# Will this change to a Trainium2 kernel pass its check?

The kernel runs 3 model parts in a row (unet, mamba780, pythia1b) on the 8 cores of one Trainium2 chip. It is written with Tile and Bass and kept as a source tree under src/, which a build step joins into one file. The check builds it, runs it in the instruction-level simulator with the race detector on, and compares the outputs with a reference. The source before the change passes.

## The change

~~~diff
--- a/src/pythia/attention.py
+++ b/src/pythia/attention.py
@@ -1,13 +1,12 @@
 from src.common.kernel import ACT, ALU, AXIS, BF
 from src.common.stream import RING, TURN, ring
-from src.pythia.config import HEAD, PAST, TOK
+from src.pythia.config import PAST, SCALE, TOK
 from src.pythia.plan import L_VP
 def scores(k, bank_t, bank):
-    s, pe, v, ap, dv = k.sb, k.pe, k.dve, k.sem("pa.pe"), k.sem("pa.dv")
-    qk = s["qk"]
-    v.wait_ge(k.sem("pq.dv"), 4)
-    v.tensor_tensor(s["prod"][:], qk[:, 0], qk[:, 1], ALU.mult).then_inc(dv, 1)
-    pe.wait_ge(k.sem("pq.dv"), 4)
+    s, pe, v, ap, dv, qk = k.sb, k.pe, k.dve, k.sem("pa.pe"), k.sem("pa.dv"), k.sb["qk"]
+    v.wait_ge(k.sem("pq.dv"), 3)
+    v.scalar_tensor_tensor(s["prod"][:], qk[:, 0], SCALE, qk[:, 1], ALU.mult, ALU.mult).then_inc(dv, 1)
+    pe.wait_ge(k.sem("pq.dv"), 3)
     pe.wait_ge(k.sem("pk.ac"), 6)
     for b in range(TOK):
         for m in range(2):
@@ -25,29 +24,39 @@
     v.wait_ge(ap, 2)
     v.tensor_reduce(mx[:, 0:1], bank[0:TOK, 0 : PAST + 1], AXIS.X, ALU.max, negate=True).then_inc(dv, 1)
     a.wait_ge(dv, 3)
-    a.activation(s["pe1"][:], bank[0:TOK, 0 : PAST + 1], ACT.Exp, bias=mx[:, 0:1], accum_out=mx[:, 1:2]).then_inc(k.sem("pa.ac"), 1)
+    a.activation(s["pe1"][:, 0 : PAST + 1], bank[0:TOK, 0 : PAST + 1], ACT.Exp, bias=mx[:, 0:1], accum_out=mx[:, 1:2]).then_inc(k.sem("pa.ac"), 1)
     v.wait_ge(k.sem("pa.ac"), 1)
     v.reciprocal(mx[:, 2:3], mx[:, 1:2]).then_inc(dv, 1)
     v.wait_ge(dv, 4)
-    v.tensor_scalar(s["pn"][:, 0 : PAST + 1], s["pe1"][:], mx[:, 2:3], None, ALU.mult).then_inc(dv, 1)
-    v.tensor_scalar(s["dg24"][:], s["eye"][0:TOK, 0:TOK], s["pe1"][:, PAST : PAST + 1], mx[:, 2:3], ALU.mult, ALU.mult).then_inc(dv, 1)
-def mix(k, bank_p, bank):
+    eye = s["eye"][0:TOK, 0:TOK]
+    v.tensor_scalar(s["dg2"][:, 0], eye, mx[:, 2:3], None, ALU.mult).then_inc(dv, 1)
+    v.scalar_tensor_tensor(s["dg2"][:, 1], eye, mx[:, 2:3], s["pe1"][:, PAST : PAST + 1].to_broadcast([TOK, TOK]), ALU.mult, ALU.mult).then_inc(dv, 1)
+def turn(k, bank_p, bank_d):
     s, pe, v, ap, dv = k.sb, k.pe, k.dve, k.sem("pa.pe"), k.sem("pa.dv")
-    pe.wait_ge(dv, 5)
-    pe.transpose(bank_p[:].bitcast(BF)[:, 0:TOK], s["pn"][:, 0:PAST], s["eye_bf"][0:TOK, 0:TOK]).then_inc(ap, 1)
+    pe.wait_ge(k.sem("pa.ac"), 1)
+    pe.transpose(bank_p[:].bitcast(BF)[:, 0:TOK], s["pe1"][:, 0:PAST], s["eye_bf"][0:TOK, 0:TOK]).then_inc(ap, 1)
     v.wait_ge(ap, 3)
     v.tensor_copy(s["pT"][:], bank_p[:].bitcast(BF)[:, 0:TOK]).then_inc(dv, 1)
     pe.wait_ge(dv, 6)
-    pe.wait_ge(k.sem("pq.ac"), 1)
-    for m in range(2):
-        pe.matmul(bank[:, TOK * m : TOK * m + TOK], s["vn"][:, 128 * m : 128 * m + 128], s["dg24"][:], start=(m == 0), stop=False, skip_group_check=True)
+    pe.matmul(bank_d[:, 0 : 2 * TOK], s["ones_f"][0:TOK, :], s["dg2"][:].rearrange("p i t -> p (i t)")).then_inc(ap, 1)
+    v.wait_ge(ap, 4)
+    v.tensor_copy(s["rp"][:].rearrange("p i t -> p (i t)"), bank_d[:, 0 : 2 * TOK]).then_inc(dv, 1)
+    v.wait_ge(dv, 8)
+    v.wait_ge(k.sem("pq.dv"), 4)
+    v.tensor_tensor(s["vT"][:], s["vT"][:], s["rp"][:, 1].unsqueeze(1).to_broadcast([128, 2, TOK]), ALU.mult).then_inc(dv, 1)
+def mix(k, bank):
+    s, pe, v, ap, dv = k.sb, k.pe, k.dve, k.sem("pa.pe"), k.sem("pa.dv")
     pe.wait_ge(dv, 7)
     pe.wait_ge(ring(k, L_VP), TURN * (L_VP // RING + 1))
     for m in range(2):
         for b in range(TOK):
             mm = pe.matmul(bank[:, TOK * m + b : TOK * m + b + 1], s["vp"][:, b, 128 * m : 128 * m + 128], s["pT"][:, b : b + 1],
-                           start=False, stop=(m * b == TOK - 1), skip_group_check=True)
+                           start=(m + b == 0), stop=(m * b == TOK - 1), skip_group_check=True)
     mm.then_inc(ap, 1)
-    v.wait_ge(ap, 4)
-    v.tensor_copy(s["mixT"][:].rearrange("p m t -> p (m t)"), bank[:, 0 : 2 * TOK]).then_inc(dv, 1)
+    v.wait_ge(ap, 5)
+    v.wait_ge(dv, 9)
+    src = bank[:, 0 : 2 * TOK].rearrange("p (m t) -> p m t", m=2)
+    v.tensor_tensor(s["prod"][:], src, s["rp"][:, 0].unsqueeze(1).to_broadcast([128, 2, TOK]), ALU.mult).then_inc(dv, 1)
+    v.wait_ge(dv, 10)
+    v.tensor_tensor(s["mixT"][:], s["prod"][:], s["vT"][:], ALU.add).then_inc(dv, 1)
 
--- a/src/pythia/config.py
+++ b/src/pythia/config.py
@@ -10,7 +10,7 @@
 SHARD |= {f"pythia1b_{x}": (EIGHT, None) for x in ("w_o", "w_down")}
 SHARD |= {f"pythia1b_{x}": (EIGHT,) for x in ("b_q", "b_k", "b_v", "b_o", "b_up", "b_down")}
 SHARD |= {f"pythia1b_{x}": (None, EIGHT, None, None) for x in ("k_past", "v_past")}
-ROWS = (("g_a", 16), ("b_a", 16), ("g_m", 16), ("b_m", 16), ("b_q", 2), ("b_k", 2), ("b_up", 8), ("b_o", 2), ("b_down", 2))
-G_A, B_A, G_M, B_M, B_Q, B_K, B_UP, B_O, B_DOWN, COS, SIN = 0, 16, 32, 48, 64, 66, 68, 76, 78, 80, 81
-NROWS = 82
+ROWS = (("g_a", 16), ("b_a", 16), ("g_m", 16), ("b_m", 16), ("b_q", 2), ("b_k", 2), ("b_up", 8), ("b_o", 2), ("b_down", 2), ("b_v", 2))
+G_A, B_A, G_M, B_M, B_Q, B_K, B_UP, B_O, B_DOWN, B_V, COS, SIN = 0, 16, 32, 48, 64, 66, 68, 76, 78, 80, 82, 83
+NROWS = 84
 
--- a/src/pythia/ffn.py
+++ b/src/pythia/ffn.py
@@ -2,15 +2,16 @@
 from src.common.stream import RING, TURN, ring
 from src.pythia.config import B_UP, CHUNKS, TOK, UP
 from src.pythia.plan import L_UP0, L_UP1
-def up(k, bank):
+def up(k, bank, blocks):
     s, pe = k.sb, k.pe
     pe.wait_ge(k.sem("pn.m"), 4)
     for load in (L_UP0, L_UP1):
         pe.wait_ge(ring(k, load), TURN * (load // RING + 1))
-    for j in range(UP):
+    for j in blocks:
         for ch in range(CHUNKS):
             mm = pe.matmul(bank[:, TOK * j : TOK * j + TOK], s["wup"][:, ch, 128 * j : 128 * j + 128], s["hm"][:, ch], start=(ch == 0), stop=(ch == 15))
-    mm.then_inc(k.sem("pf.pe"), 1)
+    if UP - 1 in blocks:
+        mm.then_inc(k.sem("pf.pe"), 1)
 def gelu(k, bank):
     s, v, a = k.sb, k.dve, k.act
     v.wait_ge(k.sem("pf.pe"), 1)
--- a/src/pythia/norm.py
+++ b/src/pythia/norm.py
@@ -1,10 +1,12 @@
 from src.common.kernel import ALU, BF
-from src.pythia.config import B_A, B_M, CHUNKS, EPS, G_A, G_M, OWN, TOK
+from src.pythia.config import CHUNKS, EPS, OWN, TOK
 def statistics(k):
     s, v, dv, st = k.sb, k.dve, k.sem("pn.dv"), k.sb["lnst"]
     v.wait_ge(k.sem("mo.r"), 32)
-    for i in range(4):
-        v.bn_stats(st[:, 6 * i : 6 * i + 6], s["xrow"][:, 512 * (i % 3) : 512 * (i % 3) + 512]).then_inc(dv, 1)
+    for i in range(3):
+        v.bn_stats(st[:, 6 * i : 6 * i + 6], s["xrow"][:, 512 * i : 512 * i + 512]).then_inc(dv, 1)
+    v.wait_ge(dv, 1)
+    v.tensor_copy(st[:, 18:24], st[:, 0:6]).then_inc(dv, 1)
     v.wait_ge(dv, 4)
     v.bn_aggr(s["lnmv"][:], st[:]).then_inc(dv, 1)
     v.wait_ge(dv, 5)
@@ -13,29 +15,26 @@
     k.pool.tensor_tensor(s["lnr"][:], s["lnr"][:], s["neghalf"][0:TOK, 0:1], ALU.pow).then_inc(k.sem("pn.pool"), 1)
     v.wait_ge(k.sem("pn.pool"), 1)
     v.tensor_scalar(s["xh"][:], s["xrow"][:], s["lnmv"][:, 0:1], s["lnr"][:, 0:1], ALU.subtract, ALU.mult).then_inc(dv, 1)
-def turn(k, bank_x, bank_h):
-    s, pe, a, tp, ac = k.sb, k.pe, k.act, k.sem("pn.pe"), k.sem("pn.ac")
-    eye = s["eye_bf"][0:TOK, 0:TOK]
-    for src, bank, sem, value in (("xrow", bank_x, "mo.r", 32), ("xh", bank_h, "pn.dv", 7)):
-        pe.wait_ge(k.sem(sem), value)
-        for ch in range(OWN):
-            mm = pe.transpose(bank[:].bitcast(BF)[:, TOK * ch : TOK * ch + TOK], s[src][:, 128 * ch : 128 * ch + 128], eye)
-        mm.then_inc(tp, 1)
-    bx, bh = (b[:].bitcast(BF)[:, 0 : TOK * OWN].rearrange("p (c t) -> p c t", t=TOK) for b in (bank_x, bank_h))
-    a.wait_ge(tp, 1)
-    a.copy(s["xT"][:, 0:OWN], bx).then_inc(ac, 1)
-    a.copy(s["xT"][:, OWN:CHUNKS], bx[:, 0 : CHUNKS - OWN]).then_inc(ac, 1)
-    a.wait_ge(tp, 2)
-    a.copy(s["xhT"][:], bh).then_inc(ac, 1)
-def affine(k):
-    s = k.sb
-    for eng, out, tmp, gain, bias, sem in ((k.dve, "ha", "pt1", G_A, B_A, "pn.h"), (k.pool, "hm", "pt2", G_M, B_M, "pn.m")):
-        h, t, done = s[out], s[tmp], k.sem(sem)
-        eng.wait_ge(k.sem("pn.ac"), 3)
-        for n, (a, b) in enumerate(((0, OWN), (OWN, CHUNKS))):
-            shape = [128, b - a, TOK]
-            g, c = (s["pcol"][:, x + a : x + b].unsqueeze(2).to_broadcast(shape) for x in (gain, bias))
-            eng.tensor_tensor(t[:, a:b], s["xhT"][:, 0 : b - a], g, ALU.mult).then_inc(done, 1)
-            eng.wait_ge(done, 2 * n + 1)
-            eng.tensor_tensor(h[:, a:b], t[:, a:b], c, ALU.add).then_inc(done, 1)
+def turn(k, src, bank, sem, value):
+    k.pe.wait_ge(k.sem(sem), value)
+    for ch in range(OWN):
+        mm = k.pe.transpose(bank[:].bitcast(BF)[:, TOK * ch : TOK * ch + TOK], k.sb[src][:, 128 * ch : 128 * ch + 128], k.sb["eye_bf"][0:TOK, 0:TOK])
+    mm.then_inc(k.sem("pn.pe"), 1)
+def chunks(bank):
+    return bank[:].bitcast(BF)[:, 0 : TOK * OWN].rearrange("p (c t) -> p c t", t=TOK)
+def affine(k, i, out, bank):
+    s, v, done = k.sb, k.dve, k.sem(("pn.h", "pn.m")[i])
+    x, t, h = chunks(bank), s["pt1"], s[out]
+    v.wait_ge(k.sem("pg.dv"), 4)
+    v.wait_ge(k.sem("pn.pe"), 1)
+    if i:
+        v.wait_ge(k.sem("pn.h"), 4)
+    for n, (a, b) in enumerate(((0, OWN), (OWN, CHUNKS))):
+        v.tensor_tensor(t[:, a:b], x[:, 0 : b - a], s["pgain"][:, 2 * i, a:b], ALU.mult).then_inc(done, 1)
+        v.wait_ge(done, 2 * n + 1)
+        v.tensor_tensor(h[:, a:b], t[:, a:b], s["pgain"][:, 2 * i + 1, a:b], ALU.add).then_inc(done, 1)
+def residual(k, bank):
+    k.act.wait_ge(k.sem("pn.pe"), 2)
+    k.act.copy(k.sb["xT"][:, 0:OWN], chunks(bank))
+    k.act.copy(k.sb["xT"][:, OWN:CHUNKS], chunks(bank)[:, 0 : CHUNKS - OWN]).then_inc(k.sem("pn.ac"), 1)
 
--- a/src/pythia/output.py
+++ b/src/pythia/output.py
@@ -9,19 +9,20 @@
 def partial(k, bank):
     s, pe = k.sb, k.pe
     pe.wait_ge(k.sem("po.dv"), 1)
-    pe.wait_ge(k.sem("pn.ac"), 2)
+    pe.wait_ge(k.sem("pn.ac"), 1)
     pe.matmul(bank[:, 0 : TOK * CHUNKS], s["eye8"][:], s["xT"][:].rearrange("p c t -> p (c t)"), start=True, stop=False, skip_group_check=True)
-    for load in (L_DN0, L_DN1, L_PO):
+    pe.wait_ge(ring(k, L_PO), TURN * (L_PO // RING + 1))
+    pe.wait_ge(k.sem("pa.dv"), 11)
+    for o in range(CHUNKS):
+        for m in range(2):
+            pe.matmul(bank[:, TOK * o : TOK * o + TOK], s["pwo"][:, m, 128 * o : 128 * o + 128], s["mixT"][:, m], start=False, stop=False, skip_group_check=True)
+    for load in (L_DN0, L_DN1):
         pe.wait_ge(ring(k, load), TURN * (load // RING + 1))
     pe.wait_ge(k.sem("pf.ac"), 1)
     for o in range(CHUNKS):
         for j in range(UP):
-            pe.matmul(bank[:, TOK * o : TOK * o + TOK], s["wdown"][:, j, 128 * o : 128 * o + 128], s["hid"][:, j], start=False, stop=False, skip_group_check=True)
-    pe.wait_ge(k.sem("pa.dv"), 8)
-    for o in range(CHUNKS):
-        for m in range(2):
-            mm = pe.matmul(bank[:, TOK * o : TOK * o + TOK], s["pwo"][:, m, 128 * o : 128 * o + 128], s["mixT"][:, m], start=False,
-                           stop=(m == 1), skip_group_check=True)
+            mm = pe.matmul(bank[:, TOK * o : TOK * o + TOK], s["wdown"][:, j, 128 * o : 128 * o + 128], s["hid"][:, j], start=False,
+                           stop=(j == UP - 1), skip_group_check=True)
     mm.then_inc(k.sem("po.pe"), 1)
 def send(k, bank):
     s, v, p, dv = k.sb, k.dve, k.pool, k.sem("po.dv")
--- a/src/pythia/plan.py
+++ b/src/pythia/plan.py
@@ -7,12 +7,12 @@
 PLAN += pack("MA", 0, [("kp", (P, TOK, HEAD), BF)])
 PLAN += pack("UW", 0, [("wup", (P, CHUNKS, 128 * UP), BF)])
 PLAN += [("wdown", (P, UP, 2048), BF, "MW", 0), ("pwo", (P, 2, 2048), BF, "MW", 32768)]
-PLAN += pack("SPARE", 4352, [("prow", (NROWS, 128), BF), ("bvrow", (1, HEAD), BF), ("pcol", (P, NROWS), F32), ("rot", (64, 64), BF)])
+PLAN += pack("SPARE", 4352, [("prow", (NROWS, 128), BF), ("pcol", (P, NROWS), F32), ("rot", (64, 64), BF)])
 PLAN += pack("UA", 2560, [("xrow", (TOK, 128 * OWN), BF)])
 PLAN += pack("UA", 6400, [
-    ("xh", (TOK, 128 * OWN), BF), ("xhT", (P, OWN, TOK), BF), ("xT", (P, CHUNKS, TOK), BF), ("ha", (P, CHUNKS, TOK), BF), ("hm", (P, CHUNKS, TOK), BF),
-    ("pt1", (P, CHUNKS, TOK), F32), ("pt2", (P, CHUNKS, TOK), F32), ("qk", (P, 2, 2, TOK), BF), ("prod", (P, 2, TOK), F32), ("vn", (TOK, HEAD), BF),
-    ("sS", (P, TOK), F32), ("pe1", (TOK, 129), F32), ("pn", (TOK, 130), BF), ("pT", (P, TOK), BF), ("dg24", (TOK, TOK), BF), ("mixT", (P, 2, TOK), BF),
+    ("xh", (TOK, 128 * OWN), BF), ("xT", (P, CHUNKS, TOK), BF), ("ha", (P, CHUNKS, TOK), BF), ("hm", (P, CHUNKS, TOK), BF), ("pgain", (P, 4, CHUNKS, TOK), BF),
+    ("pt1", (P, CHUNKS, TOK), BF), ("qk", (P, 2, 2, TOK), BF), ("vT", (P, 2, TOK), F32), ("prod", (P, 2, TOK), F32), ("sS", (P, TOK), F32),
+    ("pe1", (TOK, 130), BF), ("pT", (P, TOK), BF), ("dg2", (TOK, 2, TOK), F32), ("rp", (P, 2, TOK), F32), ("mixT", (P, 2, TOK), BF),
     ("upb", (P, UP, TOK), F32), ("hid", (P, UP, TOK), BF), ("eye8", (P, 128), BF)])
 PLAN += pack("MA", 7680, [("rv", (P, 8, 2 * TOK), F32), ("y2row", (TOK, 2048), BF), ("po", (P, CHUNKS, TOK), F32), ("ysl", (P, 2, TOK), F32),
                           ("y2s", (TOK, HEAD), BF), ("lnst", (TOK, 24), F32), ("lnmv", (TOK, 2), F32), ("lnr", (TOK, 1), F32), ("smx", (TOK, 4), F32)])
--- a/src/pythia/prep.py
+++ b/src/pythia/prep.py
@@ -1,8 +1,8 @@
-from src.common.kernel import ALU, BF
+from src.common.kernel import ACT, ALU, BF
 from src.common.stream import RING, TURN, ring
-from src.pythia.config import COS, NROWS, ROT, ROWS, SIN, TOK
+from src.pythia.config import CHUNKS, COS, NROWS, ROT, ROWS, SCALE, SIN, TOK
 from src.pythia.plan import L_KP
-NVEC = len(ROWS) + 5
+NVEC = len(ROWS) + 4
 def dmas(k):
     s, ld, ins = k.sb, k.sem("pp.ld"), k.ins
     at = 0
@@ -12,7 +12,6 @@
     for row, name in ((COS, "cos"), (SIN, "sin")):
         for half in (0, ROT):
             k.act.dma_start(out=s["prow"][row : row + 1, half : half + ROT], in_=ins[f"pythia1b_{name}"]).then_inc(ld, 16)
-    k.act.dma_start(out=s["bvrow"][:], in_=ins["pythia1b_b_v"].unsqueeze(0)).then_inc(ld, 16)
 def columns(k, bank):
     s, pe, v, dv = k.sb, k.pe, k.dve, k.sem("pp.dv")
     b, eye, rot = bank[:].bitcast(BF), s["eye"], s["rot"]
@@ -38,5 +37,9 @@
             mm = pe.transpose(bank[:, 128 * i : 128 * i + 128], s["kp"][:, b0 + i, 128 * m : 128 * m + 128], s["eye_bf"][:])
         mm.then_inc(kp, 1)
         a.wait_ge(kp, g + 1)
-        a.copy(s["kT"][:, m, b0 : b0 + 8].rearrange("p b s -> p (b s)"), bank).then_inc(ka, 1)
+        a.activation(s["kT"][:, m, b0 : b0 + 8].rearrange("p b s -> p (b s)"), bank, ACT.Copy, scale=SCALE).then_inc(ka, 1)
+def gains(k):
+    for i in range(4):
+        src = k.sb["pcol"][:, CHUNKS * i : CHUNKS * i + CHUNKS].unsqueeze(2).to_broadcast([128, CHUNKS, TOK])
+        k.dve.tensor_copy(k.sb["pgain"][:, i], src).then_inc(k.sem("pg.dv"), 1)
 
--- a/src/pythia/qkv.py
+++ b/src/pythia/qkv.py
@@ -1,36 +1,29 @@
 from src.common.kernel import ALU
 from src.common.stream import RING, TURN, ring
-from src.pythia.config import B_K, B_Q, CHUNKS, HEAD, ROT, SCALE, TOK
+from src.pythia.config import B_K, B_Q, B_V, CHUNKS, ROT, TOK
 from src.pythia.plan import L_K, L_Q, L_V
-def project(k, bank, bank_v):
-    s, pe, qp = k.sb, k.pe, k.sem("pq.pe")
+WEIGHTS = (("pwq", L_Q), ("pwk", L_K), ("pwv", L_V))
+def project(k, i, bank):
+    s, pe = k.sb, k.pe
+    w, load = WEIGHTS[i]
     pe.wait_ge(k.sem("pn.h"), 4)
-    for i, (w, load) in enumerate((("pwq", L_Q), ("pwk", L_K))):
-        pe.wait_ge(ring(k, load), TURN * (load // RING + 1))
-        for m in range(2):
-            at = TOK * (2 * i + m)
-            for ch in range(CHUNKS):
-                mm = pe.matmul(bank[i][:, TOK * m : TOK * m + TOK], s[w][:, ch, 128 * m : 128 * m + 128], s["ha"][:, ch], start=(ch == 0), stop=(ch == 15))
-        mm.then_inc(qp, 1)
-    pe.wait_ge(ring(k, L_V), TURN * (L_V // RING + 1))
-    for ch in range(CHUNKS):
-        pe.matmul(bank_v[0:TOK, 0:HEAD], s["ha"][:, ch], s["pwv"][:, ch], start=(ch == 0), stop=False)
-    pe.matmul(bank_v[0:TOK, 0:HEAD], s["ones_bf"][0:1, 0:TOK], s["bvrow"][:], start=False, stop=True).then_inc(qp, 1)
-def finish(k, bank, bank_v, bank_r):
-    s, v, pe, a, qp, dv = k.sb, k.dve, k.pe, k.act, k.sem("pq.pe"), k.sem("pq.dv")
+    pe.wait_ge(ring(k, load), TURN * (load // RING + 1))
+    for m in range(2):
+        for ch in range(CHUNKS):
+            mm = pe.matmul(bank[:, TOK * m : TOK * m + TOK], s[w][:, ch, 128 * m : 128 * m + 128], s["ha"][:, ch], start=(ch == 0), stop=(ch == 15))
+    mm.then_inc(k.sem("pq.pe"), 1)
+def finish(k, banks, bank_r):
+    s, v, pe, qp, dv = k.sb, k.dve, k.pe, k.sem("pq.pe"), k.sem("pq.dv")
     qk = s["qk"]
-    for i, col in enumerate((B_Q, B_K)):
+    def biased(out, i, col):
         v.wait_ge(qp, 1 + i)
         bias = s["pcol"][:, col : col + 2].unsqueeze(2).to_broadcast([128, 2, TOK])
-        src = bank[i][:, 0 : 2 * TOK].rearrange("p (m t) -> p m t", m=2)
-        v.tensor_tensor(qk[:, i], src, bias, ALU.add).then_inc(dv, 1)
-        if i == 0:
-            v.wait_ge(dv, 1)
-            v.tensor_scalar(qk[:, 0], qk[:, 0], SCALE, None, ALU.mult).then_inc(dv, 1)
-    pe.wait_ge(dv, 3)
+        return v.tensor_tensor(out, banks[i][:, 0 : 2 * TOK].rearrange("p (m t) -> p m t", m=2), bias, ALU.add)
+    biased(qk[:, 0], 0, B_Q).then_inc(dv, 1)
+    biased(qk[:, 1], 1, B_K).then_inc(dv, 1)
+    pe.wait_ge(dv, 2)
     pe.matmul(bank_r[0 : 2 * ROT, 0 : 2 * TOK], s["rot"][:], qk[0 : 2 * ROT, :, 0, :]).then_inc(qp, 1)
     v.wait_ge(qp, 4)
     v.tensor_copy(qk[0 : 2 * ROT, :, 0, :], bank_r[0 : 2 * ROT, 0 : 2 * TOK].rearrange("p (i t) -> p i t", i=2)).then_inc(dv, 1)
-    a.wait_ge(qp, 3)
-    a.copy(s["vn"][:], bank_v[0:TOK, 0:HEAD]).then_inc(k.sem("pq.ac"), 1)
+    biased(s["vT"][:], 2, B_V).then_inc(dv, 1)
 
--- a/src/schedule.py
+++ b/src/schedule.py
@@ -106,6 +106,7 @@
     k.pe.wait_ge(k.sem("mg.out"), 1)
     m_output.last24(k, b[4])
     m_output.hand_over(k)
+    p_prep.gains(k)
     gate.send(k)
     k.sp.wait_ge(k.sem("mo.r"), 32)
     stream.issue(k, pythia.L_DN1, weights[2:])
@@ -113,25 +114,31 @@
     on_rank0_wait(k, "un.rows", got)
 def pythia_layer(k, y1):
     b = k.ps
+    load_table(k, EXP)
     p_output.begin(k)
     p_norm.statistics(k)
-    p_norm.turn(k, b[0], b[3])
-    p_norm.affine(k)
-    p_qkv.project(k, (b[1], b[2]), b[6])
-    p_qkv.finish(k, (b[1], b[2]), b[6], b[0])
-    load_table(k, EXP)
-    p_attention.scores(k, b[3], b[5])
-    ffn.up(k, b[4])
+    p_norm.turn(k, "xh", b[3], "pn.dv", 7)
+    p_norm.affine(k, 0, "ha", b[3])
+    p_norm.affine(k, 1, "hm", b[3])
+    for i, bank in enumerate((b[1], b[2], b[6])):
+        p_qkv.project(k, i, bank)
+    p_qkv.finish(k, (b[1], b[2], b[6]), b[0])
+    p_attention.scores(k, b[4], b[5])
     p_attention.softmax(k, b[5])
+    ffn.up(k, b[7], range(0, 4))
+    p_attention.turn(k, b[0], b[3])
+    p_attention.mix(k, b[1])
+    ffn.up(k, b[7], range(4, 8))
     load_table(k, GELU)
-    ffn.gelu(k, b[4])
-    p_attention.mix(k, b[1], b[2])
-    p_output.partial(k, b[7])
+    ffn.gelu(k, b[7])
+    p_norm.turn(k, "xrow", b[4], "mo.r", 32)
+    p_norm.residual(k, b[4])
+    p_output.partial(k, b[6])
+    p_output.send(k, b[6])
     for c, bank in ((2, b[4]), (1, b[5]), (0, b[3])):
-        k.pe.wait_ge(k.sem("pf.dv"), 1)
+        k.pe.wait_ge(k.sem("pn.ac"), 1)
         m_output.project(k, c, bank)
     got = m_output.rows(k, y1)
-    p_output.send(k, b[7])
     on_rank0_wait(k, "mo.rows", got)
     k.sp.wait_ge(k.sem("mo.own"), 32)
 def store(k, i, rows):
~~~

## Review

The diff moves work between PSUM banks, adds the tile pgain inside the UA pack, and calls p_prep.gains before gate.send in src/schedule.py. This read of that file asks what runs before and after the inserted gains call.

~~~text
$ cat -n src/schedule.py | sed -n '64,143p'
64	    for x in range(2):
65	        m_conv.scale(k, x)
66	    for g, m in ((0, 1), (1, 2)):
67	        decay.fades(k, g, (b[7], b[0])[g % 2])
68	        proj.channels(k, b[3 + m], 384 + 128 * m)
69	    for x in (3, 4):
70	        m_conv.scale(k, x)
71	    for g, tiles in ((2, (0, 1)), (3, (2,)), (4, (3, 4))):
72	        decay.fades(k, g, (b[7], b[0])[g % 2])
73	        for x in tiles:
74	            m_conv.taps(k, x)
75	    load_table(k, SILU)
76	    for x in range(5):
77	        m_conv.activate(k, x)
78	    proj.gate(k, b[6], 2, "mn.dv", 2)
79	    ssd.link(k, b[7])
80	    ssd.turn(k)
81	    proj.gate(k, b[1], 1, "mc.ac", 1)
82	    m_output.residual24(k, b[0])
83	    m_output.residual(k, b[3])
84	    weights = pythia.last(k)
85	    ssd.values(k)
86	    proj.gate(k, b[2], 0, "mc.ac", 2)
87	    k.sp.wait_ge(k.sem("mo.xp"), 1)
88	    k.sp.wait_ge(k.sem("mj.pe"), 9)
89	    stream.issue(k, pythia.L_PO, weights[0:2])
90	    gate.silu(k, 2, b[6])
91	    ssd.states(k, b[7], b[0])
92	    for i, bank in ((1, b[1]), (0, b[2])):
93	        gate.silu(k, i, bank)
94	    ssd.inside(k, 2, b[4])
95	    ssd.carried(k, 2, b[7])
96	    gate.gate(k, 2, b[4])
97	    ssd.inside(k, 1, b[5])
98	    ssd.carried_pe(k, 1, b[0])
99	    ssd.inside(k, 0, b[3])
100	    gate.turn(k, 2, b[6])
101	    ssd.carried_dve(k, 1, b[0])
102	    gate.send24(k)
103	    for c, bank, out in ((1, b[5], b[1]), (0, b[3], b[2])):
104	        gate.gate(k, c, bank)
105	        gate.turn(k, c, out)
106	    k.pe.wait_ge(k.sem("mg.out"), 1)
107	    m_output.last24(k, b[4])
108	    m_output.hand_over(k)
109	    gate.send(k)
110	    k.sp.wait_ge(k.sem("mo.r"), 32)
111	    stream.issue(k, pythia.L_DN1, weights[2:])
112	    k.sp.wait_ge(k.sem("un.own"), 16)
113	    on_rank0_wait(k, "un.rows", got)
114	def pythia_layer(k, y1):
115	    b = k.ps
116	    p_output.begin(k)
117	    p_norm.statistics(k)
118	    p_norm.turn(k, b[0], b[3])
119	    p_norm.affine(k)
120	    p_qkv.project(k, (b[1], b[2]), b[6])
121	    p_qkv.finish(k, (b[1], b[2]), b[6], b[0])
122	    load_table(k, EXP)
123	    p_attention.scores(k, b[3], b[5])
124	    ffn.up(k, b[4])
125	    p_attention.softmax(k, b[5])
126	    load_table(k, GELU)
127	    ffn.gelu(k, b[4])
128	    p_attention.mix(k, b[1], b[2])
129	    p_output.partial(k, b[7])
130	    for c, bank in ((2, b[4]), (1, b[5]), (0, b[3])):
131	        k.pe.wait_ge(k.sem("pf.dv"), 1)
132	        m_output.project(k, c, bank)
133	    got = m_output.rows(k, y1)
134	    p_output.send(k, b[7])
135	    on_rank0_wait(k, "mo.rows", got)
136	    k.sp.wait_ge(k.sem("mo.own"), 32)
137	def store(k, i, rows):
138	    with k.tc.If(k.nc.sync.partition_id() == 0):
139	        k.nc.sync.dma_start(out=k.outs[i], in_=rows[:, :])
140	def run(k):
141	    arena.place(k, unet.PLAN)
142	    arena.place(k, mamba.PLAN)
143	    arena.place(k, pythia.PLAN)
~~~

Line 108 hands over and line 109 sends the gate, so the new gains call writes pgain between them, while the Mamba layer still runs. The Pythia plan places pgain in the pack UA. This grep asks which other plan lines place tiles in UA, MA, SPARE or MW, and where pack and place stand.

~~~text
$ grep -rnE '"UA"|"MA"|"SPARE"|"MW"|def pack|def place|pgain|"pg\.dv"|pp\.dv|"pcol"' src
src/mamba/plan.py:8:PLAN += pack("MW", 0, [("win", (P, KC, WIDTH), BF)])
src/mamba/plan.py:12:PLAN += pack("UA", 6400, [
src/mamba/plan.py:15:PLAN += pack("UA", 19456, [("wcol", (P, 10), BF), ("sel", (P, 4, OUT_B), BF)])
src/mamba/plan.py:19:PLAN += pack("MA", 0, [("sq", (P, CHUNKS, 384), BF)])
src/mamba/plan.py:20:PLAN += pack("MA", 0, [("sz", (P, 3, MINE), BF), ("mg", (P, 3, MINE), BF), ("gT", (P, 3, 384), BF), ("gT24", (P, 3, 24), BF), ("sqj", (P, MINE), BF)])
src/mamba/plan.py:21:PLAN += pack("MA", 7680, [("Rb", (P, 384), F32), ("uS", (P, 5, 392), BF), ("valT", (P, 3, 384), BF), ("putT", (P, 384), BF), ("getT", (P, 384), BF)])
src/mamba/plan.py:22:PLAN += pack("MA", 16992, [
src/pythia/norm.py:37:            g, c = (s["pcol"][:, x + a : x + b].unsqueeze(2).to_broadcast(shape) for x in (gain, bias))
src/pythia/output.py:7:    b = k.sb["pcol"]
src/pythia/output.py:38:    bias = s["pcol"][:, B_O : B_O + 2].unsqueeze(2).to_broadcast([128, 2, TOK])
src/pythia/plan.py:7:PLAN += pack("MA", 0, [("kp", (P, TOK, HEAD), BF)])
src/pythia/plan.py:9:PLAN += [("wdown", (P, UP, 2048), BF, "MW", 0), ("pwo", (P, 2, 2048), BF, "MW", 32768)]
src/pythia/plan.py:10:PLAN += pack("SPARE", 4352, [("prow", (NROWS, 128), BF), ("bvrow", (1, HEAD), BF), ("pcol", (P, NROWS), F32), ("rot", (64, 64), BF)])
src/pythia/plan.py:11:PLAN += pack("UA", 2560, [("xrow", (TOK, 128 * OWN), BF)])
src/pythia/plan.py:12:PLAN += pack("UA", 6400, [
src/pythia/plan.py:17:PLAN += pack("MA", 7680, [("rv", (P, 8, 2 * TOK), F32), ("y2row", (TOK, 2048), BF), ("po", (P, CHUNKS, TOK), F32), ("ysl", (P, 2, TOK), F32),
src/pythia/ffn.py:17:    bias = s["pcol"][:, B_UP : B_UP + UP].unsqueeze(2).to_broadcast([128, UP, TOK])
src/pythia/qkv.py:24:        bias = s["pcol"][:, col : col + 2].unsqueeze(2).to_broadcast([128, 2, TOK])
src/pythia/prep.py:17:    s, pe, v, dv = k.sb, k.pe, k.dve, k.sem("pp.dv")
src/pythia/prep.py:22:    v.tensor_copy(s["pcol"][:], b[:, 0:NROWS]).then_inc(dv, 1)
src/pythia/prep.py:23:    cos, sin = s["pcol"][:, COS : COS + 1], s["pcol"][:, SIN : SIN + 1]
src/schedule.py:34:    k.pe.wait_ge(k.sem("pp.dv"), 1)
src/common/arena.py:10:def pack(region, byte, tensors):
src/common/arena.py:20:def place(k, plan):
src/unet/plan.py:7:    ("groups_f", (P, 512), F32, "UA", 14944),
src/unet/plan.py:18:    ("xt", (P, 4, MINE), BF, "UA", 0),
src/unet/plan.py:19:    ("x0", (P, 512), BF, "UA", 1280),
src/unet/plan.py:20:    ("x1", (P, 128), BF, "UA", 2304),
src/unet/plan.py:21:    ("xn0", (P, 512), F32, "UA", 2560),
src/unet/plan.py:22:    ("xn1", (P, 128), F32, "UA", 4608),
src/unet/plan.py:23:    ("h0", (P, 512), BF, "UA", 5120),
src/unet/plan.py:24:    ("h1", (P, 128), BF, "UA", 6144),
src/unet/plan.py:25:    ("vrow", (16, MINE), BF, "UA", 6400),
src/unet/plan.py:26:    ("vrow4", (16, 128), BF, "UA", 6720),
src/unet/plan.py:27:    ("vec", (P, 11, 2), F32, "UA", 6976),
src/unet/plan.py:28:    ("gn_st", (P, 12), F32, "UA", 7072),
src/unet/plan.py:29:    ("gn_mv", (P, 4), F32, "UA", 7136),
src/unet/plan.py:30:    ("gn_gm", (P, 4), F32, "UA", 7168),
src/unet/plan.py:34:    ("gn_sc", (P, 2), F32, "UA", 7200),
src/unet/plan.py:35:    ("gn_bi", (P, 2), F32, "UA", 7232),
(56 lines in all)
~~~

The grep showed Mamba tiles packed in UA from bytes 6400 and 19456 at src/mamba/plan.py lines 12 and 15, and in MA from 0, 7680 and 16992, while pgain starts in UA after 6400. This read of that file asks which Mamba tiles lie over the bytes of pgain.

~~~text
$ cat -n src/mamba/plan.py | sed -n '1,50p'
1	from concourse import bass
2	from src.common.arena import pack
3	from src.common.kernel import BF, F32, P
4	from src.mamba.config import BC, CHUNKS, DT, EXTRA, MINE, OUT, OUT_A, OUT_B, U, WIDTH, Z
5	from src.unet.plan import LOADS as UNET_LOADS
6	KC = CHUNKS + EXTRA
7	PLAN = pack("CONST", 4096, [("tri", (P, 128), F32), ("ones_f", (P, 128), F32), ("mask4", (P, 512), BF), ("mask_f", (P, 512), F32)])
8	PLAN += pack("MW", 0, [("win", (P, KC, WIDTH), BF)])
9	PLAN += pack("CONST", 1632, [("tri_bf", (P, 128), BF), ("dah", (P, 18), BF), ("dal", (P, 18), BF)])
10	PLAN += pack("MO", 0, [("wom", (P, 24, OUT), BF)])
11	PLAN += pack("UG", 0, [("G", (P, 24, 384), BF)])
12	PLAN += pack("UA", 6400, [
13	    ("E", (P, 18, 128), BF), ("vald", (P, 3, MINE), BF), ("vald2", (P, 2, MINE), BF), ("S1", (P, MINE), BF), ("S2", (P, MINE), BF),
14	    ("ysum", (P, 2, MINE), F32)])
15	PLAN += pack("UA", 19456, [("wcol", (P, 10), BF), ("sel", (P, 4, OUT_B), BF)])
16	PLAN += pack("UG", 18432, [
17	    ("link", (P, 384), BF), ("put2", (P, 2, 128), BF), ("y1a", (P, 3, OUT_A), BF), ("y1b", (P, 3, OUT_B), BF), ("xb", (P, 3, OUT_B), BF),
18	    ("G24", (P, 24, 24), BF), ("ssg24", (24, 8), F32), ("y24", (24, OUT), BF), ("x24", (24, OUT), BF)])
19	PLAN += pack("MA", 0, [("sq", (P, CHUNKS, 384), BF)])
20	PLAN += pack("MA", 0, [("sz", (P, 3, MINE), BF), ("mg", (P, 3, MINE), BF), ("gT", (P, 3, 384), BF), ("gT24", (P, 3, 24), BF), ("sqj", (P, MINE), BF)])
21	PLAN += pack("MA", 7680, [("Rb", (P, 384), F32), ("uS", (P, 5, 392), BF), ("valT", (P, 3, 384), BF), ("putT", (P, 384), BF), ("getT", (P, 384), BF)])
22	PLAN += pack("MA", 16992, [
23	    ("dg", (P, 20, 128), BF), ("dskip", (P, 3, 128), BF), ("mvrow", (17, 128), BF), ("trow", (4, 640), BF), ("brow3", (1, 18), BF),
24	    ("gcol", (P, 17), F32), ("tapc", (P, 20), F32), ("b18", (P, 18), F32), ("skc", (P, 3), F32), ("rst", (P, 3), F32),
25	    ("dx", (P, 18), F32), ("dl", (P, 18), F32), ("dt", (P, 18), F32), ("da", (P, 18), F32), ("na", (P, 6), F32), ("nrl", (P, 18), F32),
26	    ("tot", (P, 18), F32), ("er", (P, 18), F32), ("de", (P, 18), F32), ("et", (P, 18), F32), ("ssq", (P, 3), F32),
27	    ("ssg", (P, 8, 3), F32), ("rs", (P, 3), F32), ("rs24", (24, 1), F32), ("selx", (P, 4, OUT_B), F32)])
28	EARLY = UNET_LOADS
29	FIRST = EARLY + 1
30	L_Z, L_ZX, L_U, L_UX, L_BC, L_BCX, L_DT, L_DTX, L_O = range(FIRST, FIRST + 9)
31	LOADS = FIRST + 9
32	def _rows(dst, src):
33	    by = src.rearrange("(r q) n -> r q n", q=160)
34	    return [(dst[:, 0:8], src.rearrange("(r q) n -> q r n", q=160)[0:128])] + [(dst[:, 8 + h], by[:, 128 + h : 160 : 2]) for h in range(2)]
35	def _extra(dst, src):
36	    last = src[1408:1440].rearrange("(c h) n -> c h n", h=2)
37	    return [(dst[:, 10], src[1280:1408]), (dst[0:96, 11], src[1440:1536]), (dst[0:16, 12:14], last)]
38	def loads(k):
39	    win, w = k.sb["win"], {x: k.ins[f"mamba780_w_{x}"] for x in ("z", "u", "dt")}
40	    mine = w["u"][:, bass.ds(k.rank(k.sp) * MINE, MINE)]
41	    out = []
42	    for at, n, src in ((Z, MINE, w["z"]), (U, MINE, mine), (BC, 256, w["u"][:, 3072:3328]), (DT, 6, w["dt"])):
43	        out += [_rows(win[:, :, at : at + n], src[0:1280]), _extra(win[:, :, at : at + n], src)]
44	    return out
45	def output_loads(k):
46	    w, rank = k.sb["wom"], k.rank(k.sp)
47	    by = k.ins["mamba780_w_o"].rearrange("(k p) n -> p k n", p=128)
48	    a, b = by[:, :, bass.ds(rank * OUT_A, OUT_A)], by[:, :, bass.ds(rank * OUT_B + 1280, OUT_B)]
49	    return [[(w[:, 0:12, 0:OUT_A], a[:, 0:12]), (w[:, 12:24, 0:OUT_A], a[:, 12:24]), (w[:, :, OUT_A:OUT], b)]]
50	def vectors(k):
~~~

The grep showed pack and place at src/common/arena.py lines 10 and 20, without their bodies. This read of that file asks how pack aligns each tile, and where the regions start and how long they are.

~~~text
$ cat -n src/common/arena.py | sed -n '1,50p'
1	from contextlib import contextmanager
2	from src.common.kernel import BF, F32, P
3	BASE, END = 16512, 229344
4	SIZES = dict(CONST=8192, UW=33280, UG=23040, UA=19968, MO=9216, PK=49152, MA=27648, MW=28928, YT=7680, SPARE=5600)
5	START, _at = {}, BASE
6	for _name, _size in SIZES.items():
7	    START[_name] = _at
8	    _at += _size
9	assert _at <= END, _at
10	def pack(region, byte, tensors):
11	    rows = []
12	    for name, shape, dtype in tensors:
13	        size = 2 if dtype == BF else 4
14	        for n in shape[1:]:
15	            size *= n
16	        rows.append((name, shape, dtype, region, byte))
17	        byte += (size + 31) // 32 * 32
18	    assert byte <= SIZES[region], (region, name, byte)
19	    return rows
20	def place(k, plan):
21	    for name, shape, dtype, region, byte in plan:
22	        k.sb[name] = k.nc.alloc_sbuf_tensor_at(name, list(shape), dtype, offset=START[region] + byte)
23	def banks(k):
24	    for i in range(8):
25	        k.ps[i] = k.nc.alloc_psum_tensor(f"bank{i}", [P, 512], F32)
26	@contextmanager
27	def section(k, name, dram=()):
28	    k.sb.touched, k.ps.touched, done = frozenset(), frozenset(), {}
29	    with k.tc.tile_critical(name=name, done=done):
30	        yield
31	        fins = {k.sem(f"{name}.{e}"): eng for e, eng in (("pe", k.pe), ("act", k.act), ("dve", k.dve), ("pool", k.pool), ("sp", k.sp))}
32	        tiles = [t[:] for t in (*(k.sb[n] for n in sorted(k.sb.touched)), *(k.ps[i] for i in sorted(k.ps.touched)), *dram)]
33	        for fin, eng in fins.items():
34	            eng.nop().then_inc(fin, 1)
35	            done[(fin, 1)] = tiles
~~~

The plan puts E, vald, vald2, S1, S2 and ysum from UA byte 6400, and alloc_sbuf_tensor_at takes fixed offsets, so pgain, behind xh, xT, ha and hm, likely covers vald or vald2. The hazards are those tiles still being read, the ordering on one engine, and the banks b[3], b[4] and b[6]. This grep asks who reads and writes vald, vald2 and ysum, and what TOK and OWN are.

~~~text
$ grep -rnE 'vald|"ysum"|"S1"|"S2"|"E"|MINE *=|MINE, |TOK *=|TOK, .* = |OWN.* = |CHUNKS.* = |SCALE.* =|"sqj"' src
src/mamba/proj.py:2:from src.mamba.config import CHUNKS, DT, MINE, WIDTH, Z
src/mamba/config.py:3:MINE = HEADS * HEAD
src/mamba/config.py:6:CHUNKS = 10
src/mamba/decay.py:59:        a.activation(s["E"][:, q], bank[:, 128 * i : 128 * i + 128], ACT.Exp, bias=s["nrl"][:, q : q + 1]).then_inc(fa, 1)
src/mamba/gate.py:13:        v.tensor_tensor(s["ysum"][:, c - 1], y, s["ysum"][:, c - 1], ALU.add).then_inc(k.sem("mg.dv"), 1)
src/mamba/gate.py:15:        y = s["ysum"][:, c - 1]
src/mamba/gate.py:20:    a.activation(s["sqj"][:], s["mg"][:, c], ACT.Square, accum_out=s["ssq"][:, c : c + 1]).then_inc(k.sem("mg.sq"), 1)
src/mamba/plan.py:4:from src.mamba.config import BC, CHUNKS, DT, EXTRA, MINE, OUT, OUT_A, OUT_B, U, WIDTH, Z
src/mamba/plan.py:13:    ("E", (P, 18, 128), BF), ("vald", (P, 3, MINE), BF), ("vald2", (P, 2, MINE), BF), ("S1", (P, MINE), BF), ("S2", (P, MINE), BF),
src/mamba/plan.py:14:    ("ysum", (P, 2, MINE), F32)])
src/mamba/plan.py:20:PLAN += pack("MA", 0, [("sz", (P, 3, MINE), BF), ("mg", (P, 3, MINE), BF), ("gT", (P, 3, 384), BF), ("gT24", (P, 3, 24), BF), ("sqj", (P, MINE), BF)])
src/mamba/plan.py:40:    mine = w["u"][:, bass.ds(k.rank(k.sp) * MINE, MINE)]
src/mamba/plan.py:42:    for at, n, src in ((Z, MINE, w["z"]), (U, MINE, mine), (BC, 256, w["u"][:, 3072:3328]), (DT, 6, w["dt"])):
src/mamba/plan.py:59:    mine = ins["taps"][:, bass.ds(k.rank(k.act) * MINE, MINE)]
src/mamba/ssd.py:19:        e = s["E"][:, 6 * c : 6 * c + 6]
src/mamba/ssd.py:41:        v.tensor_tensor(heads(s["vald"][:, c]), heads(b4[:, 512 * c : 512 * c + 384]), over(s["dt"], c, HEAD), ALU.mult).then_inc(dv, 1)
src/mamba/ssd.py:45:        v.tensor_tensor(heads(s["vald2"][:, c]), heads(s["vald"][:, c]), over(s["de"], c, HEAD), ALU.mult).then_inc(dv, 1)
src/mamba/ssd.py:47:    v.tensor_tensor(heads(s["vald"][:, 2]), heads(b5[:, 0:384]), over(s["dt"], 2, HEAD), ALU.mult).then_inc(dv, 1)
src/mamba/ssd.py:53:        pe.matmul(bank[:, 0:MINE], s["put2"][:, c], s["vald2"][:, c]).then_inc(sp, 1)
src/mamba/ssd.py:55:    v.tensor_copy(s["S1"][:], bank1[:, 0:MINE]).then_inc(dv, 1)
src/mamba/ssd.py:59:    v.tensor_tensor(s["S2"][:], s["Rb"][:], bank2[:, 0:MINE], ALU.add).then_inc(dv, 1)
src/mamba/ssd.py:66:        mm = pe.matmul(bank[:, HEAD * h : HEAD * h + HEAD], s["E"][:, 6 * c + h], s["vald"][:, c, HEAD * h : HEAD * h + HEAD],
src/mamba/ssd.py:71:    k.pe.matmul(bank[:, 0:MINE], k.sb["getT"][:, 128 * c : 128 * c + 128], k.sb["S2" if c == 2 else "S1"][:]).then_inc(k.sem("ms.pe"), 1)
src/mamba/ssd.py:74:    k.dve.tensor_tensor(heads(k.sb["ysum"][:, c - 1]), heads(bank[:, 0:MINE]), over(k.sb["er"], c, HEAD), ALU.mult).then_inc(k.sem("ms.dv"), 1)
src/pythia/config.py:1:TOK, CH, PAST, HEAD, FF = 24, 2048, 128, 256, 8192
src/pythia/config.py:2:CHUNKS = CH // 128
src/pythia/config.py:3:OWN = 12
src/pythia/config.py:7:SCALE = 0.0625
src/pythia/config.py:14:G_A, B_A, G_M, B_M, B_Q, B_K, B_UP, B_O, B_DOWN, COS, SIN = 0, 16, 32, 48, 64, 66, 68, 76, 78, 80, 81
src/unet/config.py:2:MINE = CH // 8
src/unet/config.py:3:CHUNKS = 10
src/unet/plan.py:3:from src.unet.config import CHUNKS, MINE, PITCH
~~~

vald is read by a PE matmul at src/mamba/ssd.py line 66 and vald2 by one at line 53, while DVE copies and adds follow at lines 55 and 59. TOK is 24, OWN 12, SCALE 0.0625. This read of ssd.py asks which semaphore those matmuls raise and which DVE waits follow them.

~~~text
$ cat -n src/mamba/ssd.py | sed -n '33,80p'
33	    mm.then_inc(sp, 1)
34	def values(k):
35	    s, v, a, sp, dv = k.sb, k.dve, k.act, k.sem("ms.pe"), k.sem("ms.dv")
36	    b4, b5 = k.ps[4][:].bitcast(BF), k.ps[5][:].bitcast(BF)
37	    a.wait_ge(sp, 3)
38	    a.copy(s["put2"][:].rearrange("p c n -> p (c n)"), b5[:, 512:768]).then_inc(k.sem("ms.ac"), 1)
39	    v.wait_ge(sp, 2)
40	    for c in range(2):
41	        v.tensor_tensor(heads(s["vald"][:, c]), heads(b4[:, 512 * c : 512 * c + 384]), over(s["dt"], c, HEAD), ALU.mult).then_inc(dv, 1)
42	    v.wait_ge(k.sem("md.ac"), 7)
43	    for c in range(2):
44	        v.wait_ge(dv, 4 + c)
45	        v.tensor_tensor(heads(s["vald2"][:, c]), heads(s["vald"][:, c]), over(s["de"], c, HEAD), ALU.mult).then_inc(dv, 1)
46	    v.wait_ge(k.sem("ms.ac"), 2)
47	    v.tensor_tensor(heads(s["vald"][:, 2]), heads(b5[:, 0:384]), over(s["dt"], 2, HEAD), ALU.mult).then_inc(dv, 1)
48	def states(k, bank1, bank2):
49	    s, pe, v, sp, dv = k.sb, k.pe, k.dve, k.sem("ms.pe"), k.sem("ms.dv")
50	    pe.wait_ge(dv, 7)
51	    pe.wait_ge(k.sem("ms.ac"), 2)
52	    for c, bank in enumerate((bank1, bank2)):
53	        pe.matmul(bank[:, 0:MINE], s["put2"][:, c], s["vald2"][:, c]).then_inc(sp, 1)
54	    v.wait_ge(sp, 4)
55	    v.tensor_copy(s["S1"][:], bank1[:, 0:MINE]).then_inc(dv, 1)
56	    v.tensor_tensor(heads(s["Rb"][:]), heads(bank1[:, 0:MINE]), over(s["et"], 1, HEAD), ALU.mult).then_inc(dv, 1)
57	    v.wait_ge(sp, 5)
58	    v.wait_ge(dv, 10)
59	    v.tensor_tensor(s["S2"][:], s["Rb"][:], bank2[:, 0:MINE], ALU.add).then_inc(dv, 1)
60	def inside(k, c, bank):
61	    s, pe = k.sb, k.pe
62	    pe.wait_ge(k.sem("ms.dv"), 8)
63	    for m in range(3):
64	        pe.matmul(bank[:, 128 * m : 128 * m + 128], s["valT"][:, m, 128 * c : 128 * c + 128], s["dskip"][:, m], start=(m == 0), stop=False, skip_group_check=True)
65	    for h in range(HEADS):
66	        mm = pe.matmul(bank[:, HEAD * h : HEAD * h + HEAD], s["E"][:, 6 * c + h], s["vald"][:, c, HEAD * h : HEAD * h + HEAD],
67	                       start=False, stop=(h == HEADS - 1), skip_group_check=True)
68	    mm.then_inc(k.sem("ms.pe"), 1)
69	def carried_pe(k, c, bank):
70	    k.pe.wait_ge(k.sem("ms.dv"), 11)
71	    k.pe.matmul(bank[:, 0:MINE], k.sb["getT"][:, 128 * c : 128 * c + 128], k.sb["S2" if c == 2 else "S1"][:]).then_inc(k.sem("ms.pe"), 1)
72	def carried_dve(k, c, bank):
73	    k.dve.wait_ge(k.sem("ms.pe"), 11 - 2 * c)
74	    k.dve.tensor_tensor(heads(k.sb["ysum"][:, c - 1]), heads(bank[:, 0:MINE]), over(k.sb["er"], c, HEAD), ALU.mult).then_inc(k.sem("ms.dv"), 1)
75	def carried(k, c, bank):
76	    carried_pe(k, c, bank)
77	    carried_dve(k, c, bank)
~~~

The grep also showed gate.py line 13 adding into ysum on DVE, and line 20 an activation over mg into sqj; the inserted gains call stands before gate.send. This read of gate.py asks what DVE waits for before gains, and what gate.send itself waits for.

~~~text
$ cat -n src/mamba/gate.py | sed -n '1,60p'
1	from src.common.kernel import ACT, ALU, BF
2	from src.mamba.config import MINE
3	def silu(k, c, bank):
4	    k.act.wait_ge(k.sem("mj.pe"), 9 - c)
5	    k.act.activation(k.sb["sz"][:, c], bank[:, 0:MINE], ACT.Silu, scale=k.sb["rst"][:, c : c + 1]).then_inc(k.sem("mg.ac"), 1)
6	def gate(k, c, bank):
7	    s, v, a = k.sb, k.dve, k.act
8	    v.wait_ge(k.sem("ms.pe"), 10 - 2 * c)
9	    v.wait_ge(k.sem("mg.ac"), 3 - c)
10	    y = bank[:, 0:MINE]
11	    if c:
12	        v.wait_ge(k.sem("ms.dv"), 14 - c)
13	        v.tensor_tensor(s["ysum"][:, c - 1], y, s["ysum"][:, c - 1], ALU.add).then_inc(k.sem("mg.dv"), 1)
14	        v.wait_ge(k.sem("mg.dv"), 3 - c)
15	        y = s["ysum"][:, c - 1]
16	    v.tensor_tensor(s["mg"][:, c], y, s["sz"][:, c], ALU.mult).then_inc(k.sem("mg.out"), 1)
17	    a.wait_ge(k.sem("mg.out"), 3 - c)
18	    if c < 2:
19	        a.wait_ge(k.sem("mg.sq"), 2 - c)
20	    a.activation(s["sqj"][:], s["mg"][:, c], ACT.Square, accum_out=s["ssq"][:, c : c + 1]).then_inc(k.sem("mg.sq"), 1)
21	def turn(k, c, bank):
22	    s, pe, v, n = k.sb, k.pe, k.dve, 3 - c
23	    b = bank[:].bitcast(BF)
24	    pe.wait_ge(k.sem("mg.out"), n)
25	    for m in range(3):
26	        mm = pe.transpose(b[:, 128 * m : 128 * m + 128], s["mg"][:, c, 128 * m : 128 * m + 128], s["eye_bf"][:])
27	    mm.then_inc(k.sem("mg.pe"), 1)
28	    v.wait_ge(k.sem("mg.pe"), n)
29	    src = b[:, 0:384].rearrange("p (m t) -> p m t", m=3)
30	    gain = s["gcol"][:, 14:17].unsqueeze(2)
31	    if c == 2:
32	        v.tensor_tensor(s["gT24"][:], src[:, :, 104:128], gain.to_broadcast([128, 3, 24]), ALU.mult).then_inc(k.sem("mg.t"), 1)
33	    v.tensor_tensor(s["gT"][:, :, 128 * c : 128 * c + 128], src, gain.to_broadcast([128, 3, 128]), ALU.mult).then_inc(k.sem("mg.t"), 1)
34	def send24(k):
35	    s, p = k.sb, k.pool
36	    how = dict(remote_sem=k.sem("mg.r24"), local_sem=k.sem("mg.l"))
37	    p.wait_ge(k.sem("mg.sq"), 1)
38	    p.remote_dma_broadcast_einops(s["ssg24"][:].unsqueeze(2), s["ssq"][104:128, 2:3], repeat="R p i -> S p R i", **how)
39	    p.wait_ge(k.sem("mg.t"), 1)
40	    dst = s["G24"][:].rearrange("p (r m) t -> p r (m t)", r=8)
41	    p.remote_dma_broadcast_einops(dst, s["gT24"][:].rearrange("p m t -> p (m t)"), repeat="R p f -> S p R f", **how)
42	def send(k):
43	    s, p = k.sb, k.pool
44	    how = dict(remote_sem=k.sem("mg.r"), local_sem=k.sem("mg.l"))
45	    p.wait_ge(k.sem("mg.t"), 4)
46	    p.wait_ge(k.sem("mg.sq"), 3)
47	    p.remote_dma_broadcast_einops(s["ssg"][:], s["ssq"][:], repeat="R p i -> S p R i", **how)
48	    p.remote_dma_broadcast_einops(s["G"][:], s["gT"][:], repeat="R p m t -> S p (R m) t", **how)
~~~

The schedule calls p_output.begin, p_output.partial and p_output.send, and the change moves send ahead of m_output.project; in partial it raises the wait for pa.dv from 8 to 11 and lowers that for pn.ac from 2 to 1. This read of src/pythia/output.py asks which engines, semaphores, tiles and banks begin and send use.

~~~text
$ cat -n src/pythia/output.py | sed -n '1,70p'
1	from src.common.kernel import ALU, AXIS
2	from src.common.stream import RING, TURN, ring
3	from src.pythia.config import B_DOWN, B_O, CHUNKS, HEAD, TOK, UP
4	from src.pythia.plan import L_DN0, L_DN1, L_PO
5	def begin(k):
6	    k.dve.tensor_scalar(k.sb["eye8"][:], k.sb["eye"][:], 0.125, None, ALU.mult).then_inc(k.sem("po.dv"), 1)
7	    b = k.sb["pcol"]
8	    k.dve.tensor_tensor(b[:, B_O : B_O + 2], b[:, B_O : B_O + 2], b[:, B_DOWN : B_DOWN + 2], ALU.add).then_inc(k.sem("po.dv"), 1)
9	def partial(k, bank):
10	    s, pe = k.sb, k.pe
11	    pe.wait_ge(k.sem("po.dv"), 1)
12	    pe.wait_ge(k.sem("pn.ac"), 2)
13	    pe.matmul(bank[:, 0 : TOK * CHUNKS], s["eye8"][:], s["xT"][:].rearrange("p c t -> p (c t)"), start=True, stop=False, skip_group_check=True)
14	    for load in (L_DN0, L_DN1, L_PO):
15	        pe.wait_ge(ring(k, load), TURN * (load // RING + 1))
16	    pe.wait_ge(k.sem("pf.ac"), 1)
17	    for o in range(CHUNKS):
18	        for j in range(UP):
19	            pe.matmul(bank[:, TOK * o : TOK * o + TOK], s["wdown"][:, j, 128 * o : 128 * o + 128], s["hid"][:, j], start=False, stop=False, skip_group_check=True)
20	    pe.wait_ge(k.sem("pa.dv"), 8)
21	    for o in range(CHUNKS):
22	        for m in range(2):
23	            mm = pe.matmul(bank[:, TOK * o : TOK * o + TOK], s["pwo"][:, m, 128 * o : 128 * o + 128], s["mixT"][:, m], start=False,
24	                           stop=(m == 1), skip_group_check=True)
25	    mm.then_inc(k.sem("po.pe"), 1)
26	def send(k, bank):
27	    s, v, p, dv = k.sb, k.dve, k.pool, k.sem("po.dv")
28	    v.wait_ge(k.sem("po.pe"), 1)
29	    v.tensor_copy(s["po"][:].rearrange("p c t -> p (c t)"), bank[:, 0 : TOK * CHUNKS]).then_inc(dv, 1)
30	    p.wait_ge(dv, 3)
31	    p.remote_dma_broadcast_einops(s["rv"][:], s["po"][:].rearrange("p c t -> p (c t)"), remote_sem=k.sem("po.r"), local_sem=k.sem("mg.l"),
32	                                  rearrange="R p (S f) -> S p R f")
33	def reduce(k, bank_y):
34	    s, pe, v, p, dv = k.sb, k.pe, k.dve, k.pool, k.sem("po.dv")
35	    v.wait_ge(k.sem("po.r"), 16)
36	    v.tensor_reduce(s["ysl"][:].rearrange("p m t -> p (m t)"), s["rv"][:].rearrange("p r f -> p f r"), AXIS.X, ALU.add).then_inc(dv, 1)
37	    v.wait_ge(dv, 4)
38	    bias = s["pcol"][:, B_O : B_O + 2].unsqueeze(2).to_broadcast([128, 2, TOK])
39	    v.tensor_tensor(s["ysl"][:], s["ysl"][:], bias, ALU.add).then_inc(dv, 1)
40	    pe.wait_ge(dv, 5)
41	    for m in range(2):
42	        mm = pe.transpose(bank_y[0:TOK, 128 * m : 128 * m + 128], s["ysl"][:, m], s["eye"][:])
43	    mm.then_inc(k.sem("po.pe"), 1)
44	    v.wait_ge(k.sem("po.pe"), 2)
45	    v.tensor_copy(s["y2s"][:], bank_y[0:TOK, 0:HEAD]).then_inc(dv, 1)
46	    p.wait_ge(dv, 6)
47	    p.remote_dma_broadcast_einops(s["y2row"][:], s["y2s"][:], remote_sem=k.sem("po.y"), local_sem=k.sem("mg.l"), repeat="R p c -> S p (R c)")
~~~

The diff lets m_output.project wait for pn.ac 1 in place of pf.dv 1, after p_output.send, and calls gains just after m_output.hand_over. This read of src/mamba/output.py asks which banks, tiles and engines last24, hand_over, project and rows use, and what they wait for.

~~~text
$ cat -n src/mamba/output.py | sed -n '14,93p'
14	    k.dve.tensor_copy(s["xb"][:].rearrange("p c n -> p (c n)"), bank[:, 0 : 3 * OUT_B]).then_inc(k.sem("mo.x"), 1)
15	def residual24(k, bank):
16	    s, pe, b, eye = k.sb, k.pe, bank[:].bitcast(BF), k.sb["eye_bf"]
17	    pe.transpose(b[0:24, 0:128], s["x0"][:, 360:384], eye[:])
18	    pe.transpose(b[0:24, 128:160], s["x1"][64:96, 104:128], eye[64:96, 64:96])
19	    for i, ch in enumerate(PICK):
20	        mm = pe.matmul(bank[0:24, 128 : 128 + OUT_B], s["yT"][:, ch, 360:384], s["sel"][:, i], start=(i == 0), stop=(i == 3))
21	    mm.then_inc(k.sem("mo.pe24"), 1)
22	    v = k.dve
23	    v.wait_ge(k.sem("mo.pe24"), 1)
24	    v.tensor_copy(s["x24"][:, 0:OUT_A], b[0:24, 0:OUT_A])
25	    v.tensor_copy(s["x24"][:, OUT_A:OUT], bank[0:24, 128 : 128 + OUT_B]).then_inc(k.sem("mo.dv24"), 1)
26	def scale(k, out, sums, dv, value, pool):
27	    v = k.dve
28	    v.tensor_reduce(out, sums, AXIS.X, ALU.add).then_inc(dv, 1)
29	    v.wait_ge(dv, value - 1)
30	    v.tensor_scalar(out, out, 1.0 / INNER, EPS, ALU.mult, ALU.add).then_inc(dv, 1)
31	    k.pool.wait_ge(dv, value)
32	    k.pool.tensor_tensor(out, out, k.sb["neghalf"][0 : out.shape[0], 0:1], ALU.pow).then_inc(pool, 1)
33	def last24(k, bank):
34	    s, pe, v = k.sb, k.pe, k.dve
35	    pe.wait_ge(ring(k, L_O), TURN * (L_O // RING + 1))
36	    pe.wait_ge(k.sem("mg.r24"), 32)
37	    for kk in range(24):
38	        mm = pe.matmul(bank[0:24, 0:OUT], s["G24"][:, kk], s["wom"][:, kk], start=(kk == 0), stop=(kk == 23))
39	    mm.then_inc(k.sem("mo.pe24"), 1)
40	    v.wait_ge(k.sem("mg.r24"), 32)
41	    scale(k, s["rs24"][:], s["ssg24"][:], k.sem("mo.dv24"), 3, k.sem("mo.pool24"))
42	    v.wait_ge(k.sem("mo.pool24"), 1)
43	    v.wait_ge(k.sem("mo.pe24"), 2)
44	    v.scalar_tensor_tensor(s["y24"][:], bank[0:24, 0:OUT], s["rs24"][:], s["x24"][:], ALU.mult, ALU.add).then_inc(k.sem("mo.dv24"), 1)
45	def hand_over(k):
46	    p, x, y = k.pool, k.sb["xrow"], k.sb["y24"]
47	    p.wait_ge(k.sem("mo.dv24"), 4)
48	    how = dict(remote_sem=k.sem("mo.r"), local_sem=k.sem("mg.l"), repeat="R p c -> S p (R c)")
49	    p.remote_dma_broadcast_einops(x[:, 0 : 8 * OUT_A], y[:, 0:OUT_A], **how)
50	    p.remote_dma_broadcast_einops(x[:, 8 * OUT_A :], y[:, OUT_A:OUT], **how)
51	def project(k, c, bank):
52	    s, pe, v, n = k.sb, k.pe, k.dve, 3 - c
53	    pe.wait_ge(k.sem("mg.r"), 32)
54	    for kk in range(24):
55	        mm = pe.matmul(bank[:, 0:OUT], s["G"][:, kk, 128 * c : 128 * c + 128], s["wom"][:, kk], start=(kk == 0), stop=(kk == 23))
56	    mm.then_inc(k.sem("mo.pe"), 1)
57	    v.wait_ge(k.sem("mg.r"), 32)
58	    rs = s["rs"][:, c : c + 1]
59	    scale(k, rs, s["ssg"][:, :, c], k.sem("mo.dv"), 2 * n, k.sem("mo.pool"))
60	    v.wait_ge(k.sem("mo.x"), 1)
61	    v.wait_ge(k.sem("mo.pool"), n)
62	    v.wait_ge(k.sem("mo.pe"), n)
63	    v.scalar_tensor_tensor(s["y1a"][:, c], bank[:, 0:OUT_A], rs, s["xt"][:, c], ALU.mult, ALU.add)
64	    v.scalar_tensor_tensor(s["y1b"][:, c], bank[:, OUT_A:OUT], rs, s["xb"][:, c], ALU.mult, ALU.add).then_inc(k.sem("mo.y"), 1)
65	def rows(k, dram):
66	    a, b = k.sb["y1a"][:], k.sb["y1b"][:]
67	    out = dram.rearrange("(i p) c -> p i c", p=128)
68	    first = 8 * OUT_A
69	    def moves(r):
70	        return [(out[:, :, OUT_A * r : OUT_A * r + OUT_A], a), (out[:, :, first + OUT_B * r : first + OUT_B * r + OUT_B], b)]
71	    k.pool.wait_ge(k.sem("mo.y"), 3)
72	    k.sp.wait_ge(k.sem("mo.y"), 3)
73	    for dst, src in moves(0):
74	        k.sp.dma_start(out=dst, in_=src).then_inc(k.sem("mo.own"), 16)
75	    return to_rank0(k, moves, "mo.rows")
~~~

DVE waits for ms.pe 10 at gate.py line 8 before gains, so vald and vald2 readers are ahead of pgain. A new hazard: sqj in MA spans 7072 to 7840 and rv, written by remote cores, starts at 7680. This grep asks where mg.r, mg.sq, mg.l, po.r and mo.r are waited for or raised, and where sqj, rv or a barrier stands.

~~~text
$ grep -rnE '"mg\.r"|"mg\.sq"|"mg\.l"|"po\.r"|"mo\.r"|"po\.dv"|"sqj"|"rv"|barrier|"mo\.dv24"|section\(|tile_critical' src
src/mamba/output.py:25:    v.tensor_copy(s["x24"][:, OUT_A:OUT], bank[0:24, 128 : 128 + OUT_B]).then_inc(k.sem("mo.dv24"), 1)
src/mamba/output.py:41:    scale(k, s["rs24"][:], s["ssg24"][:], k.sem("mo.dv24"), 3, k.sem("mo.pool24"))
src/mamba/output.py:44:    v.scalar_tensor_tensor(s["y24"][:], bank[0:24, 0:OUT], s["rs24"][:], s["x24"][:], ALU.mult, ALU.add).then_inc(k.sem("mo.dv24"), 1)
src/mamba/output.py:47:    p.wait_ge(k.sem("mo.dv24"), 4)
src/mamba/output.py:48:    how = dict(remote_sem=k.sem("mo.r"), local_sem=k.sem("mg.l"), repeat="R p c -> S p (R c)")
src/mamba/output.py:53:    pe.wait_ge(k.sem("mg.r"), 32)
src/mamba/output.py:57:    v.wait_ge(k.sem("mg.r"), 32)
src/mamba/gate.py:19:        a.wait_ge(k.sem("mg.sq"), 2 - c)
src/mamba/gate.py:20:    a.activation(s["sqj"][:], s["mg"][:, c], ACT.Square, accum_out=s["ssq"][:, c : c + 1]).then_inc(k.sem("mg.sq"), 1)
src/mamba/gate.py:36:    how = dict(remote_sem=k.sem("mg.r24"), local_sem=k.sem("mg.l"))
src/mamba/gate.py:37:    p.wait_ge(k.sem("mg.sq"), 1)
src/mamba/gate.py:44:    how = dict(remote_sem=k.sem("mg.r"), local_sem=k.sem("mg.l"))
src/mamba/gate.py:46:    p.wait_ge(k.sem("mg.sq"), 3)
src/mamba/plan.py:20:PLAN += pack("MA", 0, [("sz", (P, 3, MINE), BF), ("mg", (P, 3, MINE), BF), ("gT", (P, 3, 384), BF), ("gT24", (P, 3, 24), BF), ("sqj", (P, MINE), BF)])
src/pythia/norm.py:5:    v.wait_ge(k.sem("mo.r"), 32)
src/pythia/norm.py:19:    for src, bank, sem, value in (("xrow", bank_x, "mo.r", 32), ("xh", bank_h, "pn.dv", 7)):
src/pythia/output.py:6:    k.dve.tensor_scalar(k.sb["eye8"][:], k.sb["eye"][:], 0.125, None, ALU.mult).then_inc(k.sem("po.dv"), 1)
src/pythia/output.py:8:    k.dve.tensor_tensor(b[:, B_O : B_O + 2], b[:, B_O : B_O + 2], b[:, B_DOWN : B_DOWN + 2], ALU.add).then_inc(k.sem("po.dv"), 1)
src/pythia/output.py:11:    pe.wait_ge(k.sem("po.dv"), 1)
src/pythia/output.py:27:    s, v, p, dv = k.sb, k.dve, k.pool, k.sem("po.dv")
src/pythia/output.py:31:    p.remote_dma_broadcast_einops(s["rv"][:], s["po"][:].rearrange("p c t -> p (c t)"), remote_sem=k.sem("po.r"), local_sem=k.sem("mg.l"),
src/pythia/output.py:34:    s, pe, v, p, dv = k.sb, k.pe, k.dve, k.pool, k.sem("po.dv")
src/pythia/output.py:35:    v.wait_ge(k.sem("po.r"), 16)
src/pythia/output.py:36:    v.tensor_reduce(s["ysl"][:].rearrange("p m t -> p (m t)"), s["rv"][:].rearrange("p r f -> p f r"), AXIS.X, ALU.add).then_inc(dv, 1)
src/pythia/output.py:47:    p.remote_dma_broadcast_einops(s["y2row"][:], s["y2s"][:], remote_sem=k.sem("po.y"), local_sem=k.sem("mg.l"), repeat="R p c -> S p (R c)")
src/pythia/plan.py:17:PLAN += pack("MA", 7680, [("rv", (P, 8, 2 * TOK), F32), ("y2row", (TOK, 2048), BF), ("po", (P, CHUNKS, TOK), F32), ("ysl", (P, 2, TOK), F32),
src/schedule.py:110:    k.sp.wait_ge(k.sem("mo.r"), 32)
src/schedule.py:147:    with arena.section(k, "unet"):
src/schedule.py:149:    with arena.section(k, "mamba", [y0]):
src/schedule.py:152:    with arena.section(k, "pythia", [y1]):
src/schedule.py:155:    with arena.section(k, "rows"):
src/schedule.py:159:        k.pool.wait_ge(k.sem("mg.l"), 16 * 8)
src/common/arena.py:27:def section(k, name, dram=()):
src/common/arena.py:29:    with k.tc.tile_critical(name=name, done=done):
~~~

Those lines show mg.r waited for at src/mamba/output.py 53 and 57, nowhere else, and no barrier in src/. In the changed order partial and send run before both waits, so a lagging core's sqj write is not ordered with rv. This grep asks whether the documentation says that the race detector follows remote writes across cores.

~~~text
$ grep -rnE '[Rr]ace|vector clock|happens.before' docs
(library or docs, not printed)
~~~

The transposes, score bank and pcol waits are still unread. src/pythia/prep.py fills pcol on DVE, raising pp.dv at line 22, and scales the transposed keys; gains reads pcol. This read of prep.py asks which waits stand between the pcol writes and later DVE reads, and how the keys are copied.

~~~text
$ cat -n src/pythia/prep.py | sed -n '1,45p'
1	from src.common.kernel import ALU, BF
2	from src.common.stream import RING, TURN, ring
3	from src.pythia.config import COS, NROWS, ROT, ROWS, SIN, TOK
4	from src.pythia.plan import L_KP
5	NVEC = len(ROWS) + 5
6	def dmas(k):
7	    s, ld, ins = k.sb, k.sem("pp.ld"), k.ins
8	    at = 0
9	    for name, n in ROWS:
10	        k.act.dma_start(out=s["prow"][at : at + n, :], in_=ins[f"pythia1b_{name}"].rearrange("(k p) -> k p", p=128)).then_inc(ld, 16)
11	        at += n
12	    for row, name in ((COS, "cos"), (SIN, "sin")):
13	        for half in (0, ROT):
14	            k.act.dma_start(out=s["prow"][row : row + 1, half : half + ROT], in_=ins[f"pythia1b_{name}"]).then_inc(ld, 16)
15	    k.act.dma_start(out=s["bvrow"][:], in_=ins["pythia1b_b_v"].unsqueeze(0)).then_inc(ld, 16)
16	def columns(k, bank):
17	    s, pe, v, dv = k.sb, k.pe, k.dve, k.sem("pp.dv")
18	    b, eye, rot = bank[:].bitcast(BF), s["eye"], s["rot"]
19	    pe.wait_ge(k.sem("pp.ld"), 16 * NVEC)
20	    pe.transpose(b[:, 0:NROWS], s["prow"][:], s["eye_bf"][0:NROWS, 0:NROWS]).then_inc(k.sem("pp.pe"), 1)
21	    v.wait_ge(k.sem("pp.pe"), 1)
22	    v.tensor_copy(s["pcol"][:], b[:, 0:NROWS]).then_inc(dv, 1)
23	    cos, sin = s["pcol"][:, COS : COS + 1], s["pcol"][:, SIN : SIN + 1]
24	    v.wait_ge(dv, 1)
25	    v.tensor_scalar(sin[32:64], sin[32:64], -1.0, None, ALU.mult).then_inc(dv, 1)
26	    v.tensor_scalar(rot[:], eye[0:64, 0:64], cos[0:64], None, ALU.mult).then_inc(dv, 1)
27	    v.wait_ge(dv, 3)
28	    v.scalar_tensor_tensor(rot[:, 0:32], eye[0:64, 32:64], sin[0:64], rot[:, 0:32], ALU.mult, ALU.add).then_inc(dv, 1)
29	    v.scalar_tensor_tensor(rot[:, 32:64], eye[0:64, 0:32], sin[0:64], rot[:, 32:64], ALU.mult, ALU.add).then_inc(dv, 1)
30	def keys(k, banks):
31	    s, pe, a, kp, ka = k.sb, k.pe, k.act, k.sem("pk.pe"), k.sem("pk.ac")
32	    pe.wait_ge(ring(k, L_KP), TURN * (L_KP // RING + 1))
33	    for g in range(6):
34	        m, b0, bank = g // 3, 8 * (g % 3), banks[g % 2][:].bitcast(BF)
35	        if g >= 2:
36	            pe.wait_ge(ka, g - 1)
37	        for i in range(8):
38	            mm = pe.transpose(bank[:, 128 * i : 128 * i + 128], s["kp"][:, b0 + i, 128 * m : 128 * m + 128], s["eye_bf"][:])
39	        mm.then_inc(kp, 1)
40	        a.wait_ge(kp, g + 1)
41	        a.copy(s["kT"][:, m, b0 : b0 + 8].rearrange("p b s -> p (b s)"), bank).then_inc(ka, 1)
~~~

The docs grep did not show how the detector treats a remote DMA into a peer. In prep.py, line 24 closes gains by waiting for pp.dv 1 after pcol. Whether ACT.Copy with scale builds, and the scores bank b[4], stay open. Is the lost mg.r order reported?

## Verdict

1. The change moves p_output.send ahead of m_output.project and puts gains before gate.send.
2. gains: pgain lies at UA 11776 to 14848, over vald and vald2. gate.py line 8 makes DVE wait for ms.pe 10 at c=0, after the PE readers at ssd.py lines 53 and 66. prep.py line 24 covers pcol. Closed.
3. b[3]: ffn.up waits for pn.m 4 before turn reuses the bank. b[6]: DVE reads the bank into vT before pT raises pa.dv to 7, for which mix waits. Closed. The inner lines of scores on b[4], and ACT.Copy with scale, remain open and weigh less.
4. rv: MA 7680 to 9216, written on every core by the broadcast at pythia/output.py line 31. sqj starts at 2304+2304+2304+160=7072 and ends at 7072+768=7840, so 160 bytes are shared. ACT writes sqj at gate.py line 20.
5. Before, project ran first: DVE waited for mg.r 32 (mamba/output.py line 57), which gate.send raises after mg.sq 3, so sqj was finished on each peer before DVE filled po for send.
6. Now the mg.r waits come after send. mo.r comes from hand_over, which waits for mo.dv24 4; y24 needs mg.sq 1 through mg.r24, not the Square of c=0. The grep over src/ shows no other mg.r wait and no barrier.
7. A peer's last sqj write and the remote rv write are unordered: data race.

Forecast: data race.

## The check

~~~text
tile_stack_unet_mamba780_pythia1b.py: 34 modules, 1662 lines
E   concourse.bass_interp.WorkerRaceCondition: Worker process crashed during simulation: 2 (exit code 1), 3 (exit code 1), 4 (exit code 1), 5 (exit code 1), 6 (exit code 1), 7 (exit code 1), 8 (exit code 1)
E   Worker 2 raised bass_rust.RaceCondition: Multi-core race on timed_kernel/rv_238: prior op issued by core 1, current op issued by core 0 (detected on core 1)
E   WRITE(timed_kernel/rv_238) without proper synchronization with prior op WRITE(timed_kernel/sqj_176) which is core 1 Activation instruction #125, but this WRITE is only synchronized with core 1 Activation instructions through #123.
E   Prior Instruction I-2331 : ACT Activation wait:S[mg_sq]>=2 out=[dt.bfloat16@timed_kernel/sqj_176_set:[[384, 128], [1, 384]], dt.float32@timed_kernel/ssq_202_set:[[3, 128], [1, 1]]] in=[dt.bfloat16@timed_kernel/mg_173_set:[[1152, 128], [1, 384]], 0, 1, 0] func=ActivationFunctionType.Square  update:S[mg_sq]++1 layer=timed_kernel
E   Current Instruction I-3284 :  PL RemoteDMABroadcastHostgenTriggerAnt wait:S[po_dv]>=3 out=[dt.float32@timed_kernel/rv_238_set:[[384, 128], [1, 384]]] in=[dt.float32@timed_kernel/po_240_set:[[384, 128], [1, 384]]] contiguous_bytes=192 remote_sem=214 remote_sem_name=po_r local_sem_update=SyncUpdate(sync_type='semaphore', id=188, ant_name='mg_l', update_mode='sem-add-imm', update_value=16, update_reg=None) src_stride_d=192 src_stride_i=262144 src_stride_j=0 dst_stride_s=192 dst_stride_i=262144 dst_stride_j=0 dim_i=128 dim_j=1 dst_shared=False cce=0 cce_dtype=0 replica_group_size=8 port_peer_only=False  layer=timed_kernel
E   Prior WRITE AP: PhysicalAccessPattern(ap=[[384, 128], [1, 384]], offset=0, dtype=dt.bfloat16, dynamic_ap_info=None, memref='timed_kernel/sqj_176', memsetref='timed_kernel/sqj_176_set', shape_register=None, bass_ap=None)
E   Current WRITE AP: PhysicalAccessPattern(ap=[[384, 128], [1, 48]], offset=0, dtype=dt.float32, dynamic_ap_info=None, memref='timed_kernel/rv_238', memsetref='timed_kernel/rv_238_set', shape_register=None, bass_ap=None)
E   Shadow view of prior WRITE:1699
E   Shadow view of current WRITE:2606
E   Prior Instruction Traceback:
E     File "test_sim_stack_unet_mamba780_pythia1b.py", line 1161, in test_tile_stack_unet_mamba780_pythia1b
E       _rtest()
E     File "test_sim_stack_unet_mamba780_pythia1b.py", line 867, in test_tile_stack_unet_mamba780_pythia1b
E       _ret = tile_stack_unet_mamba780_pythia1b_kernel(tc, ins, outs)
E     File "src/main.py:9, in tile_stack_unet_mamba780_pythia1b_kernel
E       schedule__run(common_kernel__Kernel(tc, ins, outs))
E     File "src/schedule.py:157, in schedule__run
E       schedule__mamba_layer(k, y0)
E     File "src/schedule.py:104, in schedule__mamba_layer
E       mamba_gate__gate(k, c, bank)
E     File "src/mamba/gate.py:20, in mamba_gate__gate
E       a.activation(s["sqj"][:], s["mg"][:, c], common_kernel__ACT.Square, accum_out=s["ssq"][:, c : c + 1]).then_inc(k.sem("mg.sq"), 1)
E   Current Instruction Traceback:
E     File "test_sim_stack_unet_mamba780_pythia1b.py", line 1161, in test_tile_stack_unet_mamba780_pythia1b
E       _rtest()
E     File "test_sim_stack_unet_mamba780_pythia1b.py", line 867, in test_tile_stack_unet_mamba780_pythia1b
E       _ret = tile_stack_unet_mamba780_pythia1b_kernel(tc, ins, outs)
E     File "src/main.py:9, in tile_stack_unet_mamba780_pythia1b_kernel
E       schedule__run(common_kernel__Kernel(tc, ins, outs))
E     File "src/schedule.py:160, in schedule__run
E       schedule__pythia_layer(k, y1)
E     File "src/schedule.py:137, in schedule__pythia_layer
E       pythia_output__send(k, b[6])
E     File "src/pythia/output.py:32, in pythia_output__send
E       p.remote_dma_broadcast_einops(s["rv"][:], s["po"][:].rearrange("p c t -> p (c t)"), remote_sem=k.sem("po.r"), local_sem=k.sem("mg.l"),
E     File "concourse/bass.py", line 830, in remote_dma_broadcast_einops
E   (The other workers' errors are in this exception's `raised`, and on stderr.)
1 failed
~~~

## Finding the cause

The run answered yes: worker 2 reports a multi-core race on rv, where core 0's broadcast write meets core 1's Square into sqj, instruction #125, ordered just through #123. This grep of check.log asks whether the other workers name the same tile or a second one.

~~~text
$ grep -rnE 'Multi-core race|without proper synchronization|SemaphoreRace|uninitialized|potentially conflicting' check.log
32:bass_rust.RaceCondition: Multi-core race on timed_kernel/rv_238: prior op issued by core 4, current op issued by core 0 (detected on core 4)
92:bass_rust.RaceCondition: Multi-core race on timed_kernel/rv_238: prior op issued by core 5, current op issued by core 0 (detected on core 5)
152:bass_rust.RaceCondition: Multi-core race on timed_kernel/rv_238: prior op issued by core 6, current op issued by core 0 (detected on core 6)
212:bass_rust.RaceCondition: Multi-core race on timed_kernel/rv_238: prior op issued by core 1, current op issued by core 0 (detected on core 1)
272:bass_rust.RaceCondition: Multi-core race on timed_kernel/rv_238: prior op issued by core 2, current op issued by core 0 (detected on core 2)
332:bass_rust.RaceCondition: Multi-core race on timed_kernel/rv_238: prior op issued by core 3, current op issued by core 0 (detected on core 3)
392:bass_rust.RaceCondition: Multi-core race on timed_kernel/rv_238: prior op issued by core 7, current op issued by core 0 (detected on core 7)
451:E   Worker 2 raised bass_rust.RaceCondition: Multi-core race on timed_kernel/rv_238: prior op issued by core 1, current op issued by core 0 (detected on core 1)
452:E   WRITE(timed_kernel/rv_238) without proper synchronization with prior op WRITE(timed_kernel/sqj_176) which is core 1 Activation instruction #125, but this WRITE is only synchronized with core 1 Activation instructions through #123.
~~~

Worker 2's message names rv and sqj, whose bytes lie in the MA region. The send order now lacks the mg.r wait on the sender. This grep in src/ asks where the changed code waits for mg.r and po.dv and where send and project stand in src/schedule.py.

~~~text
$ grep -rnE '"mg\.r"|"po\.dv"|p_output\.|m_output\.project|gate\.send|po\.pe' src
src/mamba/output.py:53:    pe.wait_ge(k.sem("mg.r"), 32)
src/mamba/output.py:57:    v.wait_ge(k.sem("mg.r"), 32)
src/mamba/gate.py:44:    how = dict(remote_sem=k.sem("mg.r"), local_sem=k.sem("mg.l"))
src/pythia/output.py:6:    k.dve.tensor_scalar(k.sb["eye8"][:], k.sb["eye"][:], 0.125, None, ALU.mult).then_inc(k.sem("po.dv"), 1)
src/pythia/output.py:8:    k.dve.tensor_tensor(b[:, B_O : B_O + 2], b[:, B_O : B_O + 2], b[:, B_DOWN : B_DOWN + 2], ALU.add).then_inc(k.sem("po.dv"), 1)
src/pythia/output.py:11:    pe.wait_ge(k.sem("po.dv"), 1)
src/pythia/output.py:26:    mm.then_inc(k.sem("po.pe"), 1)
src/pythia/output.py:28:    s, v, p, dv = k.sb, k.dve, k.pool, k.sem("po.dv")
src/pythia/output.py:29:    v.wait_ge(k.sem("po.pe"), 1)
src/pythia/output.py:35:    s, pe, v, p, dv = k.sb, k.pe, k.dve, k.pool, k.sem("po.dv")
src/pythia/output.py:44:    mm.then_inc(k.sem("po.pe"), 1)
src/pythia/output.py:45:    v.wait_ge(k.sem("po.pe"), 2)
src/schedule.py:102:    gate.send24(k)
src/schedule.py:110:    gate.send(k)
src/schedule.py:118:    p_output.begin(k)
src/schedule.py:136:    p_output.partial(k, b[6])
src/schedule.py:137:    p_output.send(k, b[6])
src/schedule.py:140:        m_output.project(k, c, bank)
src/schedule.py:163:        p_output.reduce(k, k.ps[6])
~~~

The changed scores and turn use b[4], b[5], b[0] and b[3], and the inner lines of scores stayed unread before the run. This read of src/pythia/attention.py asks which reader of b[4] comes before the later reuse.

~~~text
$ cat -n src/pythia/attention.py | sed -n '1,62p'
1	from src.common.kernel import ACT, ALU, AXIS, BF
2	from src.common.stream import RING, TURN, ring
3	from src.pythia.config import PAST, SCALE, TOK
4	from src.pythia.plan import L_VP
5	def scores(k, bank_t, bank):
6	    s, pe, v, ap, dv, qk = k.sb, k.pe, k.dve, k.sem("pa.pe"), k.sem("pa.dv"), k.sb["qk"]
7	    v.wait_ge(k.sem("pq.dv"), 3)
8	    v.scalar_tensor_tensor(s["prod"][:], qk[:, 0], SCALE, qk[:, 1], ALU.mult, ALU.mult).then_inc(dv, 1)
9	    pe.wait_ge(k.sem("pq.dv"), 3)
10	    pe.wait_ge(k.sem("pk.ac"), 6)
11	    for b in range(TOK):
12	        for m in range(2):
13	            mm = pe.matmul(bank_t[:, b : b + 1], s["kT"][:, m, b], qk[:, 0, m, b : b + 1], start=(b + m == 0), stop=(b == TOK - 1 and m == 1), skip_group_check=True)
14	    mm.then_inc(ap, 1)
15	    v.wait_ge(ap, 1)
16	    v.tensor_copy(s["sS"][:], bank_t[:, 0:TOK]).then_inc(dv, 1)
17	    pe.wait_ge(dv, 1)
18	    for m in range(2):
19	        pe.matmul(bank[0:TOK, PAST : PAST + 1], s["prod"][:, m], s["ones_f"][:, 0:1], start=(m == 0), stop=(m == 1))
20	    pe.wait_ge(dv, 2)
21	    pe.transpose(bank[0:TOK, 0:PAST], s["sS"][:], s["eye"][:]).then_inc(ap, 1)
22	def softmax(k, bank):
23	    s, v, a, ap, dv, mx = k.sb, k.dve, k.act, k.sem("pa.pe"), k.sem("pa.dv"), k.sb["smx"]
24	    v.wait_ge(ap, 2)
25	    v.tensor_reduce(mx[:, 0:1], bank[0:TOK, 0 : PAST + 1], AXIS.X, ALU.max, negate=True).then_inc(dv, 1)
26	    a.wait_ge(dv, 3)
27	    a.activation(s["pe1"][:, 0 : PAST + 1], bank[0:TOK, 0 : PAST + 1], ACT.Exp, bias=mx[:, 0:1], accum_out=mx[:, 1:2]).then_inc(k.sem("pa.ac"), 1)
28	    v.wait_ge(k.sem("pa.ac"), 1)
29	    v.reciprocal(mx[:, 2:3], mx[:, 1:2]).then_inc(dv, 1)
30	    v.wait_ge(dv, 4)
31	    eye = s["eye"][0:TOK, 0:TOK]
32	    v.tensor_scalar(s["dg2"][:, 0], eye, mx[:, 2:3], None, ALU.mult).then_inc(dv, 1)
33	    v.scalar_tensor_tensor(s["dg2"][:, 1], eye, mx[:, 2:3], s["pe1"][:, PAST : PAST + 1].to_broadcast([TOK, TOK]), ALU.mult, ALU.mult).then_inc(dv, 1)
34	def turn(k, bank_p, bank_d):
35	    s, pe, v, ap, dv = k.sb, k.pe, k.dve, k.sem("pa.pe"), k.sem("pa.dv")
36	    pe.wait_ge(k.sem("pa.ac"), 1)
37	    pe.transpose(bank_p[:].bitcast(BF)[:, 0:TOK], s["pe1"][:, 0:PAST], s["eye_bf"][0:TOK, 0:TOK]).then_inc(ap, 1)
38	    v.wait_ge(ap, 3)
39	    v.tensor_copy(s["pT"][:], bank_p[:].bitcast(BF)[:, 0:TOK]).then_inc(dv, 1)
40	    pe.wait_ge(dv, 6)
41	    pe.matmul(bank_d[:, 0 : 2 * TOK], s["ones_f"][0:TOK, :], s["dg2"][:].rearrange("p i t -> p (i t)")).then_inc(ap, 1)
42	    v.wait_ge(ap, 4)
43	    v.tensor_copy(s["rp"][:].rearrange("p i t -> p (i t)"), bank_d[:, 0 : 2 * TOK]).then_inc(dv, 1)
44	    v.wait_ge(dv, 8)
45	    v.wait_ge(k.sem("pq.dv"), 4)
46	    v.tensor_tensor(s["vT"][:], s["vT"][:], s["rp"][:, 1].unsqueeze(1).to_broadcast([128, 2, TOK]), ALU.mult).then_inc(dv, 1)
47	def mix(k, bank):
48	    s, pe, v, ap, dv = k.sb, k.pe, k.dve, k.sem("pa.pe"), k.sem("pa.dv")
49	    pe.wait_ge(dv, 7)
50	    pe.wait_ge(ring(k, L_VP), TURN * (L_VP // RING + 1))
51	    for m in range(2):
52	        for b in range(TOK):
53	            mm = pe.matmul(bank[:, TOK * m + b : TOK * m + b + 1], s["vp"][:, b, 128 * m : 128 * m + 128], s["pT"][:, b : b + 1],
54	                           start=(m + b == 0), stop=(m * b == TOK - 1), skip_group_check=True)
55	    mm.then_inc(ap, 1)
56	    v.wait_ge(ap, 5)
57	    v.wait_ge(dv, 9)
58	    src = bank[:, 0 : 2 * TOK].rearrange("p (m t) -> p m t", m=2)
59	    v.tensor_tensor(s["prod"][:], src, s["rp"][:, 0].unsqueeze(1).to_broadcast([128, 2, TOK]), ALU.mult).then_inc(dv, 1)
60	    v.wait_ge(dv, 10)
61	    v.tensor_tensor(s["mixT"][:], s["prod"][:], s["vT"][:], ALU.add).then_inc(dv, 1)
~~~

check.log shows a race on rv on cores 1 to 7 with core 0 as issuer, the printed lines naming sqj for core 1, and attention.py shows sS read from b[4] before the later reuse. mg.r is waited for at src/mamba/output.py 53 and 57 alone, after send at src/schedule.py 137. Does a wait for mg.r on Pool before the broadcast cure it?

The message names the Square at src/mamba/gate.py line 20, which writes sqj on core 1, and core 0's broadcast into rv at src/pythia/output.py line 32. Both lie in MA: sqj covers bytes 7072 to 7840, rv starts at 7680. Before, project stood ahead of send, and its DVE wait for mg.r 32 (src/mamba/output.py line 57) came before DVE filled po. mg.r is raised by gate.send after mg.sq 3, so each peer had finished its last Square. The change put p_output.send at src/schedule.py line 137, ahead of project at line 140. The waits for mg.r24 and mo.r that still stand ahead of send leave a peer's Square for c=0 unordered: Activation is synchronized through #123, while the write is #125.

~~~diff
--- a/src/pythia/output.py
+++ b/src/pythia/output.py
@@ -28,6 +28,7 @@
     s, v, p, dv = k.sb, k.dve, k.pool, k.sem("po.dv")
     v.wait_ge(k.sem("po.pe"), 1)
     v.tensor_copy(s["po"][:].rearrange("p c t -> p (c t)"), bank[:, 0 : TOK * CHUNKS]).then_inc(dv, 1)
+    p.wait_ge(k.sem("mg.r"), 32)
     p.wait_ge(dv, 3)
     p.remote_dma_broadcast_einops(s["rv"][:], s["po"][:].rearrange("p c t -> p (c t)"), remote_sem=k.sem("po.r"), local_sem=k.sem("mg.l"),
                                   rearrange="R p (S f) -> S p R f")
~~~

The race between rv and sqj should go away, because Pool issues the broadcast after mg.r 32, which each core raises after its third Square. send keeps its early place before project. The kernel likely passes, with the comparison of the outputs not yet seen.

~~~text
tile_stack_unet_mamba780_pythia1b.py: 34 modules, 1663 lines
Relative error of output 0 in the simulator: 2.764e-03
Relative error of output 1 in the simulator: 4.465e-03
Relative error of output 2 in the simulator: 5.302e-03
1 passed
~~~

## Why

By src/mamba/plan.py and src/pythia/plan.py, the tiles sqj and rv share bytes 7680 to 7840 of MA. A core's Activation engine writes sqj at src/mamba/gate.py line 20, and the broadcast in p_output.send writes rv on its peers. The change moved send ahead of m_output.project, whose DVE wait for mg.r 32 had come before the copy into po; gate.send raises mg.r after mg.sq 3. The waits that remained ahead of send left a peer's last Square unordered: the failing run named Activation #125, synchronized only through #123. The passing run differs by one line, the Pool wait for mg.r 32.

In these runs the broadcast into rv held where a wait for mg.r 32 stood before it, on DVE ahead of the po copy or on Pool, and raced where the schedule placed all mg.r waits after send.

Read before the verdict: src/schedule.py:64-143, src/mamba/plan.py:1-50, src/common/arena.py:1-50, src/mamba/ssd.py:33-80, src/mamba/gate.py:1-60, src/pythia/output.py:1-70, src/mamba/output.py:14-93, src/pythia/prep.py:1-45.
